# Will this change to a Trainium2 kernel pass its check?

The kernel runs 3 model parts in a row (mamba780, stable3, mt5d) on the 8 cores of one Trainium2 chip. It is written with Tile and Bass and kept as a source tree under src/, which a build step joins into one file. The check builds it, runs it in the instruction-level simulator with the race detector on, and compares the outputs with a reference. The source before the change passes.

## The change

~~~diff
--- a/src/schedule.py
+++ b/src/schedule.py
@@ -21,10 +21,12 @@
     m = mamba_plan.Weights(core)
     m_out = mamba_out.Output(core, m)
     s = stable_plan.Weights(core)
-    for i in range(3):
-        s.load(i)
     kt = stable_keys.Transposer(core)
-    for i in range(6):
+    s.load(0)
+    kt.load(0)
+    s.load(1)
+    s.load(2)
+    for i in range(1, 6):
         kt.load(i)
     s.load_small(core)
     t_gains = mt5_plan.Gains(core)
@@ -35,18 +37,18 @@
     m_out.send(*mamba.front(core, m, early))
     folded.begin()
     folded.tile(0)
+    kt.pump(CHUNK)
     y0 = m_out.finish()
     folded.tile(1)
     folded.tile(2)
     folded.rows()
-    kt.pump(CHUNK)
     folded.scale_singles()
-    kt.pump(2, "a")
+    t_gains = t_gains.columns(core)
+    tab = tables.Tables(core, s)
+    kt.pump(3, "a")
     cached = stable_plan.Values(core)
     xn = norm.normalized(core, s, y0)
-    kt.pump(3, "a")
-    t_gains = t_gains.columns(core)
-    tab = tables.Tables(core, s)
+    kt.pump(2, "a")
     h = norm.transposed(core, s, xn)
     new_token = qkv.Turned(core, s, qkv.project(h, folded))
     turned = new_token.queries()
~~~

## Review

The diff reorders calls in src/schedule.py: kt.load(0) moves ahead of s.load(1), kt.pump(CHUNK) moves ahead of m_out.finish(), and t_gains.columns with tables.Tables move ahead of a kt.pump. Which calls stand around these lines, and what order do they have before the change?

~~~text
$ cat -n src/schedule.py | sed -n '1,80p'
1	from src.common.consts import Consts
2	from src.common.warm import Warmer
3	from src.handover import Handover
4	from src.mamba780 import layer as mamba
5	from src.mamba780 import outproj as mamba_out
6	from src.mamba780 import plan as mamba_plan
7	from src.mt5d import layer as mt5
8	from src.mt5d import memory as mt5_memory
9	from src.mt5d import norm as mt5_norm
10	from src.mt5d import plan as mt5_plan
11	from src.mt5d import selfattn as mt5_self
12	from src.mt5d.blocks import PAIRS, SLOTS, Heads
13	from src.stable3 import fold, norm, oproj, qkv, scores, softmax, tables, values
14	from src.stable3 import keys as stable_keys
15	from src.stable3 import plan as stable_plan
16	CHUNK = 5
17	def run(core):
18	    nc, stream = core.nc, core.stream
19	    nc.scalar.preload_act_table_set(Consts.LN_EXP)
20	    core.consts = Consts(core)
21	    m = mamba_plan.Weights(core)
22	    m_out = mamba_out.Output(core, m)
23	    s = stable_plan.Weights(core)
24	    for i in range(3):
25	        s.load(i)
26	    kt = stable_keys.Transposer(core)
27	    for i in range(6):
28	        kt.load(i)
29	    s.load_small(core)
30	    t_gains = mt5_plan.Gains(core)
31	    folded = fold.Fold(core, s)
32	    def early():
33	        s.small_vectors(core)
34	        folded.diagonals(m.acts)
35	    m_out.send(*mamba.front(core, m, early))
36	    folded.begin()
37	    folded.tile(0)
38	    y0 = m_out.finish()
39	    folded.tile(1)
40	    folded.tile(2)
41	    folded.rows()
42	    kt.pump(CHUNK)
43	    folded.scale_singles()
44	    kt.pump(2, "a")
45	    cached = stable_plan.Values(core)
46	    xn = norm.normalized(core, s, y0)
47	    kt.pump(3, "a")
48	    t_gains = t_gains.columns(core)
49	    tab = tables.Tables(core, s)
50	    h = norm.transposed(core, s, xn)
51	    new_token = qkv.Turned(core, s, qkv.project(h, folded))
52	    turned = new_token.queries()
53	    kt.pump(2, "av")
54	    new_token.keys_and_values()
55	    spread = scores.spread_queries(core, s, tab, turned, kt)
56	    out = stable_plan.Output(core)
57	    own = new_token.own_scores()
58	    sc, sm = scores.CacheScores(core, s, kt, spread), softmax.Softmax(core, s)
59	    mix = values.Mix(core, s, tab, sm.p)
60	    sc.chunk(CHUNK)
61	    sc.chunk(CHUNK)
62	    sm.row_parts(0, sc.out)
63	    sc.chunk(CHUNK)
64	    cached.load_last()
65	    out.load("near")
66	    sm.row_maximum(0, own, 2)
67	    sc.chunk()
68	    sm.exponents(0, sc.out, 3)
69	    sm.row_parts(1, sc.out)
70	    sc.chunk()
71	    sm.row_maximum(1, own, 2)
72	    sc.chunk()
73	    sm.exponents(1, sc.out, 3)
74	    sm.row_parts(2, sc.out)
75	    mix.group_total(0)
76	    mix.chunk(0, cached)
77	    sm.row_maximum(2, own, 2)
78	    mix.chunk(1, cached)
79	    handover = Handover(core, s)
80	    sm.exponents(2, sc.out, 3)
~~~

The lines show run: stable_keys.Transposer is built at line 26, and in the old order kt.pump(CHUNK) follows folded.rows() and m_out.finish(). The name stable_keys in the diff comes from src/stable3/keys.py. Where does Transposer place its tiles, and what does pump write?

~~~text
$ cat -n src/stable3/keys.py | sed -n '1,80p'
1	from src.common.transpose import transpose
2	from src.common.types import BF, P
3	from src.stable3 import config as c
4	from src.stable3 import plan
5	PER_BANK = 8
6	CHUNK_BLOCKS = plan.CHUNK // 2 * c.BLOCKS
7	UNITS = c.PAIRS * c.BLOCKS // PER_BANK
8	PER_CHUNK = CHUNK_BLOCKS // PER_BANK
9	class Transposer:
10	    BEFORE, BESIDE = (0, 1, 6, 7), (0, 1, 4, 7)
11	    def __init__(self, core):
12	        self.core, self.keys = core, plan.Keys(core)
13	        self.done, self.chunks = 0, []
14	        self.load = self.keys.load
15	    def block(self, pair, k):
16	        i = pair * c.BLOCKS + k
17	        assert i < self.done * PER_BANK, "this block has not been transposed"
18	        return self.chunks[i // CHUNK_BLOCKS][:, i % CHUNK_BLOCKS, :]
19	    def pump(self, units, engines="vavav", banks=BEFORE):
20	        for n in range(min(units, UNITS - self.done)):
21	            self._step(self.done, engines[n % len(engines)], banks[self.done % len(banks)])
22	            self.done += 1
23	    def _bank(self, b):
24	        return self.core.arena.bank(b, [P, PER_BANK, P], BF, name=f"s_kt{self.done}bank{b}")
25	    def _step(self, unit, engine, bank):
26	        ps = self._bank(bank)
27	        self._fill(unit)(ps)
28	        self._empty(unit)(self.core.nc.scalar if engine == "a" else self.core.nc.vector, ps)
29	    def _fill(self, unit):
30	        chunk, at = divmod(unit * PER_BANK, CHUNK_BLOCKS)
31	        if at == 0:
32	            self.chunks.append(self.keys.transposed_chunk(chunk))
33	        flat = self.keys.raw[chunk][:].rearrange("p b f -> p (b f)")
34	        def fill(ps):
35	            for j in range(PER_BANK):
36	                last = transpose(self.core, ps[:, j, :], flat[:, (at + j) * P : (at + j + 1) * P])
37	            return last
38	        return fill
39	    def _empty(self, unit):
40	        chunk, at = divmod(unit * PER_BANK, CHUNK_BLOCKS)
41	        dst = self.chunks[chunk][:, at : at + PER_BANK, :]
42	        scalar = self.core.nc.scalar
43	        return lambda engine, ps: (engine.copy if engine is scalar else engine.tensor_copy)(dst, ps[:])
~~~

keys.py shows pump writing by default arena banks 0, 1, 6, 7 (lines 10, 19 and 24), load being plan.Keys.load, and the chunks coming from transposed_chunk. The calls plan.Keys and plan.Weights lead to src/stable3/plan.py. Where do the key and weight tiles sit?

~~~text
$ cat -n src/stable3/plan.py | sed -n '1,80p'
1	from src.common import stream, vectors
2	from src.common.types import BF, F32, P
3	from src.common.vectors import rows_of
4	from src.stable3 import config as c
5	CHUNK = 16
6	class Weights:
7	    def __init__(self, core):
8	        self.core, self.width = core, 3 * c.COLS
9	        region = core.arena.region("wqkv")
10	        self.small = core.arena.region("l2")
11	        self.late = core.arena.region("l2b")
12	        self.tiles, self.at = [], {}
13	        for i, (first, count) in enumerate(c.TILES):
14	            blocks = list(range(first, first + count))
15	            blocks += [k + c.KX for k in blocks if k + c.KX < c.KD]
16	            self.at.update({k: (i, n) for n, k in enumerate(blocks)})
17	            size = len(blocks) * self.width
18	            t = region.tile([P, size + 8], BF, name=f"s_wqkv{i}")
19	            core.nc.vector.memset(t[:, size:], 0.0)
20	            self.tiles.append(t)
21	    def load(self, i):
22	        t, (first, count) = self.tiles[i], c.TILES[i]
23	        parts = []
24	        for j, n in enumerate("qkv"):
25	            src = self.core.ins["stable3_w_" + n]
26	            for at, start in ((0, first),) + (((count, first + c.KX),) if first + c.KX < c.KD else ()):
27	                rows = stream.rows_by_block(src[start * P : (start + count) * P, :], P)
28	                dst = t[:, at * self.width : (at + count) * self.width].rearrange("p (k c) -> p k c", k=count)
29	                parts.append((dst[:, :, j * c.COLS : (j + 1) * c.COLS], rows))
30	        self.core.stream.load(t, *parts)
31	    def blocks_of(self, tile):
32	        return [k for k, (i, _) in self.at.items() if i == tile]
33	    def columns(self, k, first, last):
34	        tile, n = self.at[k]
35	        return self.tiles[tile][:, n * self.width + first : n * self.width + last]
36	    def load_small(self, core):
37	        ins, small = core.ins, core.consts.keep
38	        self.rows = small.tile([2 * c.KD, P], BF, name="s_rows")
39	        for i, n in enumerate(("g_a", "b_a")):
40	            stream.small(core, self.rows[i * c.KD : (i + 1) * c.KD, :], rows_of(ins["stable3_" + n]), "gpsimd")
41	        self.angle_row = small.tile([1, 2 * c.HALF], BF, name="s_anglerow")
42	        for i, n in enumerate(("cos", "sin")):
43	            stream.small(core, self.angle_row[:, i * c.HALF : (i + 1) * c.HALF], ins["stable3_" + n][:, :], "gpsimd")
44	    def small_vectors(self, core):
45	        nc, t = core.nc, core.consts.keep.tile
46	        ps = vectors.columns(core, self.rows, 1, "s_rowps")
47	        self.gains, self.gains32 = t([P, 2, c.KD], BF, name="s_gains"), t([P, 2, c.KD], F32, name="s_gains32")
48	        for tile in (self.gains, self.gains32):
49	            nc.vector.tensor_copy(tile[:].rearrange("p i k -> p (i k)"), ps[:])
50	        ps = vectors.on_all_partitions(core, self.angle_row, c.B, 1, "s_angleps")
51	        self.angles = t([c.B, 2, c.HALF], F32, name="s_angles")
52	        nc.vector.tensor_copy(self.angles[:].rearrange("b i e -> b (i e)"), ps[:])
53	def cache_view(cache, first, count):
54	    return cache[first : first + count].rearrange("b h (p s) e -> (h p) b (s e)", s=c.SLO)
55	SLOT = CHUNK * c.SLO * c.E * 2
56	class Keys:
57	    def __init__(self, core):
58	        self.core, self.at = core, core.arena.region("kt").at
59	        self.raw = []
60	        for i in range(c.B // CHUNK):
61	            t = core.arena.place(self.at + (i + 1) * SLOT, [P, CHUNK, c.SLO * c.E], BF, f"s_kin{i}")
62	            self.raw.append(t)
63	    def load(self, i):
64	        t = self.raw[i]
65	        self.core.stream.load(t, (t[:], cache_view(self.core.ins["stable3_k_past"], i * CHUNK, CHUNK)))
66	    def transposed_chunk(self, i):
67	        return self.core.arena.place(self.at + i * SLOT, [P, CHUNK // 2 * c.BLOCKS, P], BF, f"s_kt{i}")
68	class Values:
69	    def __init__(self, core):
70	        self.core, self.chunks = core, []
71	        region = core.arena.region("vc")
72	        for _ in range(c.B // CHUNK - 1):
73	            self._load(region)
74	    def load_last(self):
75	        self._load(self.core.arena.region("vlast"))
76	    def _load(self, region):
77	        i = len(self.chunks)
78	        t = region.tile([P, CHUNK, c.SLO * c.E], BF, name=f"s_v{i}")
79	        self.core.stream.load(t, (t[:], cache_view(self.core.ins["stable3_v_past"], i * CHUNK, CHUNK)))
80	        self.chunks.append(t)
~~~

keys.py line 24 shows each PSUM tile of pump taken from core.arena.bank, which is likely in src/common/arena.py beside the consts and transpose modules. How does bank place a new tile in the same bank as an earlier one?

~~~text
$ cat -n src/common/arena.py | sed -n '1,80p'
1	from src.common.types import BF, BYTES, F32
2	BANK = 2048
3	SBUF_PLAN = {
4	    "kt": (0, 71_680),
5	    "vc": (71_680, 51_200),
6	    "vlast": (61_440, 10_240),
7	    "l1": (71_680, 51_200),
8	    "wqkv": (122_880, 38_496),
9	    "so": (122_880, 20_480),
10	    "l2b": (143_360, 17_920),
11	    "mw": (161_376, 33_952),
12	    "l2": (161_376, 33_952),
13	    "keep": (195_328, 17_248),
14	    "tw": (0, 61_440),
15	    "tm": (71_680, 51_200),
16	    "l3": (161_376, 33_952),
17	}
18	def size_of(shape, dtype):
19	    need = BYTES[dtype]
20	    for n in shape[1:]:
21	        need *= n
22	    return -(-need // 32) * 32
23	class Region:
24	    def __init__(self, arena, name):
25	        self.arena, self.name = arena, name
26	        self.at, self.size = SBUF_PLAN[name]
27	        self.end = self.at + self.size
28	    def tile(self, shape, dtype=BF, name=None):
29	        need = size_of(shape, dtype)
30	        assert self.at + need <= self.end, f"region {self.name} is full at {name}: {need} > {self.end - self.at}"
31	        offset, self.at = self.at, self.at + need
32	        return self.arena.place(offset, shape, dtype, name)
33	class Arena:
34	    def __init__(self, sbuf, psum):
35	        self.sbuf, self.psum = sbuf, psum
36	        self.places = {}
37	    def region(self, name):
38	        return Region(self, name)
39	    def place(self, offset, shape, dtype, name):
40	        self.places[name] = (offset, size_of(shape, dtype))
41	        return self.sbuf.tile(list(shape), dtype, offset=offset, name=name)
42	    def over(self, old, shape, dtype=BF, name=None):
43	        at, size = self.places[old]
44	        assert size_of(shape, dtype) <= size, f"{name} does not fit over {old}"
45	        return self.place(at, shape, dtype, name)
46	    def bank(self, first, shape, dtype=F32, name=None):
47	        return self.psum.tile(list(shape), dtype, offset=first * BANK, name=name)
~~~

plan.py line 67 puts transposed chunk i at slot i and line 61 puts raw i at slot i+1; arena.py line 47 fixes PSUM offsets by bank number. The hazards are banks 0, 1, 6, 7 against accumulators alive across folded.tile and m_out.finish, the stream load order and the engine order. Which banks does the Fold class in src/stable3/fold.py, imported by schedule.py, hold?

~~~text
$ cat -n src/stable3/fold.py | sed -n '1,80p'
1	from src.common.matmul import BankGroup
2	from src.common.types import ALU, BF, P
3	from src.stable3 import config as c
4	HALF = 3 * c.COLS // 2
5	BLOCK = 120
6	BLOCKS = 2 * HALF // BLOCK
7	PAIRS = (2, 6)
8	class Fold:
9	    def __init__(self, core, w):
10	        self.core, self.w, self.turn = core, w, 0
11	    def diagonals(self, spare):
12	        self.diag = spare.tile([P, c.KD, P], BF, name="s_gaindiag")
13	        gains = self.w.gains[:, 0, :].unsqueeze(2).to_broadcast([P, c.KD, P])
14	        self.core.nc.gpsimd.affine_select(
15	            out=self.diag[:], in_=gains, pattern=[[0, c.KD], [-1, P]], compare_op=ALU.is_equal, fill=0.0, base=0, channel_multiplier=1
16	        )
17	        self.parts = spare.tile([P, 2, BLOCKS], BF, name="s_biasparts")
18	    def begin(self):
19	        nc, bank = self.core.nc, self.core.arena.bank
20	        self.ps, self.columns = bank(4, [P, 2, 512], name="s_qkvps"), bank(0, [P, BLOCKS], name="s_biasps")
21	        self.halves = [BankGroup(nc, BLOCKS + c.KX) for _ in range(2)]
22	        self.bias = BankGroup(nc, c.KD * BLOCKS)
23	    def add(self, half, lhsT, k):
24	        self.halves[half](self.ps[:, half, :HALF], lhsT, self.w.columns(k, half * HALF, (half + 1) * HALF))
25	    def tile(self, i):
26	        for k in self.w.blocks_of(i):
27	            if k >= c.KX:
28	                continue
29	            twins = [k, k + c.KX] if k + c.KX < c.KD else [k]
30	            for j in twins:
31	                for m in range(BLOCKS):
32	                    self.bias(self.columns[:, m : m + 1], self.w.columns(j, m * BLOCK, m * BLOCK + P), self.w.gains[:, 1, j : j + 1])
33	            if len(twins) == 2:
34	                self._scale(k, twins)
35	    def scale_singles(self):
36	        for k in range(c.KD - c.KX, c.KX):
37	            own = self.w.columns(k, 0, 2 * HALF)
38	            self.core.nc.vector.tensor_scalar(own, own, self.w.gains32[:, 0, k : k + 1], None, op0=ALU.mult)
39	    def _scale(self, k, twins):
40	        nc, own = self.core.nc, self.w.columns(k, 0, 2 * HALF)
41	        ps = self.core.arena.bank(PAIRS[self.turn % 2], [P, 2, 512], name=f"s_foldps{k}")
42	        for half in range(2):
43	            for n, j in enumerate(twins):
44	                cols = self.w.columns(j, half * HALF, (half + 1) * HALF)
45	                nc.tensor.matmul(ps[:, half, :HALF], lhsT=self.diag[:, j, :], rhs=cols, start=n == 0, stop=n == 1)
46	        (nc.vector.tensor_copy if self.turn % 2 else nc.scalar.copy)(own.rearrange("p (i f) -> p i f", i=2), ps[:, :, :HALF])
47	        self.turn += 1
48	    def rows(self):
49	        nc, parts, ident = self.core.nc, self.parts, self.core.consts.ident
50	        nc.vector.tensor_copy(parts[:, 0, :], self.columns[:])
51	        nc.vector.scalar_tensor_tensor(parts[:, 1, :], parts[:, 0, :], -1.0, self.columns[:], op0=ALU.mult, op1=ALU.add)
52	        for m in range(BLOCKS):
53	            half, first = divmod(m * BLOCK, HALF)
54	            for i in range(2):
55	                column = parts[:BLOCK, i, m : m + 1].to_broadcast([BLOCK, P])
56	                self.halves[half](self.ps[:, half, first : first + BLOCK], column, ident[:BLOCK, :BLOCK])
~~~

fold.py line 20 puts s_biasps in bank 0 at begin; line 32 accumulates in it in each tile(i), and lines 50-51 read it in rows. After the change pump's first unit asks for bank 0 between tile(0) and tile(1). How does the Tile library treat a tile placed at an offset where an older tile is still used later?

~~~text
$ grep -rnE 'overlap|offset: |released|evict|deadlock|stale' lib/concourse
(library or docs, not printed)
~~~

The result showed deadlock reports in lib/concourse/tile_scheduler.py lines 95-172, including slot waits, but not how a tile placed by offset meets an older one. The docs pages on Tile are the next source, from the name psum.tile with offset in arena.py line 47. Which page states that rule for tiles at overlapping offsets?

~~~text
$ grep -rnE 'overlap|offset=|releas' docs
(library or docs, not printed)
~~~

The page docs/trainium-docs/programming-models/02-tile.md, lines 48-61, was found to describe placing by offset, tiles that may overlap, and a first write that waits for earlier tiles. Which users does that wait cover when the older tile is used again after the newer tile's first write?

~~~text
$ cat -n docs/trainium-docs/programming-models/02-tile.md | sed -n '44,95p'
(library or docs, not printed)
~~~

02-tile.md lines 48-66 showed that the first write to a tile is held until every earlier-written tile sharing its bytes has been used for the last time. Pump unit 0 in bank 0 is therefore held until s_biasps is done with in rows. Whether this is a cycle depends on issue order: does the kernel pin program order, or use dependency exemptions, anywhere in src?

~~~text
$ grep -rnE 'manual_schedule|tile_critical|add_manual_dep|no_dep|TileContext|psum_pool|tile_pool|sbuf_pool|\.psum|priority|scheduling|Arena\(|reuse_waits|in_order' src
src/main.py:32:    with tc.sbuf_pool(name="arena", bufs=1) as sbuf, tc.psum_pool(name="banks", bufs=1) as psum:
src/main.py:33:        core = Core(tc, ins, outs, Arena(sbuf, psum))
src/main.py:35:        with tc.manual_schedule():
src/common/arena.py:35:        self.sbuf, self.psum = sbuf, psum
src/common/arena.py:47:        return self.psum.tile(list(shape), dtype, offset=first * BANK, name=name)
src/common/stream.py:37:        with self.core.tc.tile_critical(done=values):
~~~

The grep of src found one manual_schedule, at src/main.py line 35, and no manual dependency or no-dependency call. SKILL.md line 167 tied tc.manual_schedule to the order chosen by the scheduler. Does the 02-tile.md page, whose rule on offsets is read, say that manual_schedule keeps each engine in program order?

~~~text
$ grep -rnE manual_schedule docs/trainium-docs/programming-models/02-tile.md
(library or docs, not printed)
~~~

The accesses themselves stay open: fold.py line 32 calls a BankGroup from src/common/matmul.py and keys.py line 36 calls transpose from src/common/transpose.py. Which engine do those two issue on, and how many tiles do the TILES of src/stable3 hold?

~~~text
$ grep -rnE 'def transpose|nc\.tensor\.(transpose|matmul)|self\.nc\.tensor|class BankGroup|TILES =|^ *(KX|KD|BLOCKS|PAIRS|COLS|B)\b.*=' src
src/stable3/norm.py:22:def transposed(core, w, xn):
src/stable3/config.py:2:B = 96
src/stable3/config.py:8:COLS = HEADS * E
src/stable3/config.py:9:KD = 20
src/stable3/config.py:10:KX = 12
src/stable3/config.py:11:TILES = ((0, 4), (4, 4), (8, 4))
src/stable3/config.py:15:PAIRS = B // 2
src/stable3/config.py:16:BLOCKS = 5
src/stable3/plan.py:66:    def transposed_chunk(self, i):
src/stable3/fold.py:6:BLOCKS = 2 * HALF // BLOCK
src/stable3/fold.py:7:PAIRS = (2, 6)
src/stable3/fold.py:45:                nc.tensor.matmul(ps[:, half, :HALF], lhsT=self.diag[:, j, :], rhs=cols, start=n == 0, stop=n == 1)
src/stable3/scores.py:12:        nc.tensor.matmul(ps[:], lhsT=tables.spread_block(k), rhs=turned[:], start=True, stop=True)
src/stable3/softmax.py:23:        nc.tensor.matmul(flat, lhsT=self.part[:, bs], rhs=self.core.consts.ident[:], start=True, stop=True)
src/stable3/softmax.py:30:        nc.tensor.transpose(ps[:], self.wide[bs, :, :].rearrange("b n s -> b (n s)"), core.consts.ident[bs, bs])
src/stable3/oproj.py:26:            self.core.nc.tensor.matmul(self.ps[:], lhsT=lhsT, rhs=rhs, start=True, stop=False)
src/stable3/oproj.py:28:            self.core.nc.tensor.matmul(self.ps[:], lhsT=head(self.mixes, h), rhs=self.out.far[:, h, :], start=False, stop=h == self.heads - 1)
src/mamba780/mix.py:8:    nc.tensor.matmul(ps[:], lhsT=putget[:, 0, :], rhs=putget[:, 1, :], start=True, stop=True)
src/mamba780/mix.py:34:        nc.tensor.matmul(ps[rows, h // 2, :], lhsT=values[:, h, :], rhs=weights[:, h, :], start=True, stop=True)
src/mamba780/mix.py:52:        core.nc.tensor.matmul(total[:], lhsT=squares[:, m, :], rhs=core.consts.ones[:, :1], start=m == 0, stop=m == c.VB - 1)
src/mamba780/config.py:4:KD = D // P
src/mamba780/config.py:15:COLS = D // CORES
src/mamba780/inproj.py:6:def transposed_input(core, w, g_a):
src/common/transpose.py:1:def transpose(core, out, in_):
src/common/transpose.py:4:    return core.nc.tensor.transpose(out, in_, ident[:n, :n])
src/common/transpose.py:5:def transpose_blocks(core, out, src, blocks):
src/common/warm.py:2:COLS = 512
src/common/warm.py:10:            self.core.nc.tensor.matmul(self.out[:, :cols], lhsT=zeros[:, :P], rhs=zeros[:, :cols], start=True, stop=True)
src/common/vectors.py:12:    core.nc.tensor.matmul(ps[:], lhsT=core.consts.ones[:1, :partitions], rhs=row[:], start=True, stop=True)
src/common/matmul.py:1:class BankGroup:
src/common/matmul.py:6:        return self.nc.tensor.matmul(out, lhsT=lhsT, rhs=rhs, start=first, stop=self.done == self.total, skip_group_check=True)
src/common/matmul.py:9:        nc.tensor.matmul(out, lhsT=lhsT, rhs=rhs, start=i == 0, stop=i == len(pairs) - 1)
src/common/norms.py:11:    nc.tensor.matmul(out_psum, lhsT=core.consts.ones32[:n, : out_psum.shape[0]], rhs=diag, start=True, stop=True)
src/mt5d/norm.py:33:        nc.tensor.matmul(ps[:], lhsT=core.consts.ones[:], rhs=squares[:, j, :], start=j == 0, stop=j == c.KD - 1)
src/mt5d/config.py:5:KD = D // P
src/mt5d/config.py:17:COLS = D // CORES
src/mt5d/memory.py:5:def transposed(core, w):
src/mt5d/attention.py:11:            core.nc.tensor.matmul(ps[:, s, :], lhsT=weight[:, first : first + P], rhs=h[:, j, :], start=j == 0, stop=j == c.KD - 1)
src/mt5d/blocks.py:28:PAIRS = Blocks(P, 6, 1, 2, (((0, 64), (64, 64)),))
~~~

02-tile.md line 184 says manual_schedule without engines keeps the written order on each engine; matmul.py line 6 and transpose.py line 4 issue on nc.tensor; config.py line 11 gives three TILES. Main.py line 35, found by the src grep, opens manual_schedule. Does schedule.run lie inside that region?

~~~text
$ cat -n src/main.py | sed -n '24,50p'
24	        "mt5d_w_k": cols,
25	        "mt5d_w_v": cols,
26	        "mt5d_w_gate": cols,
27	        "mt5d_w_up": cols,
28	        "mt5d_w_down": cols,
29	    }
30	def tile_stack_mamba780_stable3_mt5d_kernel(tc, ins, outs):
31	    nc = tc.nc
32	    with tc.sbuf_pool(name="arena", bufs=1) as sbuf, tc.psum_pool(name="banks", bufs=1) as psum:
33	        core = Core(tc, ins, outs, Arena(sbuf, psum))
34	        core.stream = Stream(core)
35	        with tc.manual_schedule():
36	            schedule.run(core)
~~~

The result shows that run lies inside manual_schedule (main.py lines 35-36), so each engine keeps the written order. The bank 0 hazard is therefore decided on read lines. The new stream load order, the banks used by m_out.finish and the move of t_gains.columns and tables.Tables stay open. Does the check report the cycle on bank 0?

## Verdict

1. The change puts kt.pump(CHUNK) after folded.tile(0), ahead of m_out.finish, folded.tile(1), tile(2) and rows. It also moves kt.load(0), t_gains.columns and tables.Tables.
2. Bank 0: fold.py line 20 places s_biasps there in begin. Line 32 accumulates into it in every tile(i), and lines 50-51 read it in rows.
3. keys.py lines 10 and 21 give pump's unit 0 bank 0, placed by offset through arena.py line 47. Before, schedule.py called pump at line 42, after rows at line 41, so the last use of s_biasps was already issued.
4. Now unit 0's transpose is the first write of an overlapping tile. 02-tile.md line 48 makes it wait for the last use of s_biasps, which is in rows.
5. main.py lines 35-36 call schedule.run in manual_schedule; line 184 of that page keeps each engine in written order. The transpose (transpose.py line 4) and the BankGroup matmuls (matmul.py line 6) are both on nc.tensor. The transpose stands ahead of tile(1)'s matmuls, and rows reads their sums after them. The transpose waits for rows, which waits behind the transpose: a cycle.
6. Bank 6 is also shared with s_foldps (fold.py line 41), but each such tile is copied out at line 46 within _scale, so the waits there end.
7. Open: the stream order of kt.load(0), banks inside m_out.finish, and the bank use of columns and Tables. These weigh less than the cycle in step 5, which likely stops the build.

Forecast: deadlock.

## The check

~~~text
tile_stack_mamba780_stable3_mt5d.py: 45 modules, 1716 lines
E   concourse.bass_interp.DeadlockException: Deadlock detected!
E   Tile s_v0_1035 (needed by I-2937, InstRemoteWaitInc from src/common/stream.py:37) is waiting for a slot of tag 'offset=71680 bytes=10240 bufs=1 align_bytes=32' of pool 'arena' (bufs=1); live tiles on the bytes of that tag's free slots: m_every_199, m_x_128.
E   Tile s_kt0bank0_766 (needed by I-768, InstMatmult from src/common/transpose.py:4) is waiting for a slot of tag 'offset=0 bytes=2048 bufs=1 align_bytes=32' of pool 'banks' (bufs=1); all of that tag's slots are held by s_biasps_677.
E   If the tiles on a line above must be live at the same time, raise bufs= for their tag or give some of them another tag.
E   If tiles on the same bytes must be live at the same time, give one of them other bytes, for example with offset= or a larger ring window.
Core 0 deadlocked waiting for tile slot s_v0_1035 (space=SB, bytes=1310720, tag=Some("offset=71680 bytes=10240 bufs=1 align_bytes=32_arena_95")) in I-2937
Core 0 deadlocked waiting for tile slot s_kt0bank0_766 (space=PSUM, bytes=262144, tag=Some("offset=0 bytes=2048 bufs=1 align_bytes=32_banks_98")) in I-768
(cores stuck: [0]; every core's waits and its program are in check.log)
1 failed
~~~

## Finding the cause

The message shows a scheduler deadlock: s_kt0bank0 wants bank 0, held by s_biasps, and s_v0 is stuck at bytes of m_every and m_x. The s_kt0bank0 line confirms bank 0; the s_v0 line is likely downstream or a second cycle. Which banks does each arena.bank call of src name, so that a free one can be chosen?

~~~text
$ grep -rnE 'bank\(|banks=|\.over\(|m_every|m_x\b' src
src/stable3/norm.py:28:        ps = core.arena.bank(bank, [P, blocks, P], BF, name=f"s_xt{bank}")
src/stable3/values.py:13:        self.total = core.arena.bank(5, [P, c.HEADS, c.B], name="s_lps")
src/stable3/values.py:15:        self.folded = core.arena.over("s_qspread", [P, c.PAIRS, parts, c.HEADS], BF, name="s_pv")
src/stable3/values.py:31:        self.sums = core.arena.bank(0, [P, c.PAIRS, 2, c.HEADS], name="s_ops")
src/stable3/values.py:38:        ps = core.arena.bank((4, 7, 2)[i % 3], [P, PAIRS_A_CHUNK, parts, c.HEADS], name=f"s_pvps{i}")
src/stable3/tables.py:23:        ps = core.arena.bank(1, [P, c.BLOCKS, c.E], BF, name="s_tableps")
src/stable3/fold.py:20:        self.ps, self.columns = bank(4, [P, 2, 512], name="s_qkvps"), bank(0, [P, BLOCKS], name="s_biasps")
src/stable3/fold.py:41:        ps = self.core.arena.bank(PAIRS[self.turn % 2], [P, 2, 512], name=f"s_foldps{k}")
src/stable3/scores.py:10:        kt.pump(1, banks=kt.BEFORE)
src/stable3/scores.py:11:        ps = core.arena.bank(3 - k % 2, [P, c.PAIRS, 2, c.HEADS], name=f"s_qsps{k}")
src/stable3/scores.py:30:            self.ps = self.core.arena.bank(5 + bank, [P, PAIRS_A_BANK, c.COMBOS, c.HEADS], name=f"s_sps{bank}")
src/stable3/softmax.py:21:        ps = self.core.arena.bank(bank, [c.B, c.HEADS, c.SHI], name=f"s_maxps{g}")
src/stable3/softmax.py:29:        ps = core.arena.bank(bank, [P, GROUP], BF, name=f"s_maxrow{g}")
src/stable3/qkv.py:33:        ps = core.arena.bank(2, [c.E, c.HEADS, c.B], BF, name="s_qtps")
src/stable3/oproj.py:11:    ps = core.arena.bank(5, [P, c.NEAR], name="s_nearps")
src/stable3/oproj.py:24:            self.ps = self.core.arena.bank(0, [P, c.FAR], name="s_farps")
src/stable3/keys.py:19:    def pump(self, units, engines="vavav", banks=BEFORE):
src/stable3/keys.py:23:    def _bank(self, b):
src/stable3/keys.py:24:        return self.core.arena.bank(b, [P, PER_BANK, P], BF, name=f"s_kt{self.done}bank{b}")
src/stable3/keys.py:26:        ps = self._bank(bank)
src/mamba780/mix.py:7:    ps = core.arena.bank(6, [P, c.T], name="m_linkps")
src/mamba780/mix.py:14:    ps = core.arena.bank(2, [P, c.VB, P], BF, name="m_valps")
src/mamba780/mix.py:31:    ps = core.arena.bank(3, [P, c.VB, c.T], name="m_mixps")
src/mamba780/mix.py:50:    total = core.arena.bank(2, [P, 1], name="m_sqps")
src/mamba780/inproj.py:10:        ps = a.bank(bank, [P, count, c.T], BF, name=f"m_xt{bank}")
src/mamba780/inproj.py:23:    ps = a.bank(6, [P, c.T], F32, name="m_rps")
src/mamba780/inproj.py:31:        self.ps = core.arena.bank(bank, [P, blocks, c.T], F32, name=name)
src/mamba780/decay.py:8:    ps = core.arena.bank(6, [P, c.HEADS], F32, name="m_dtps")
src/mamba780/decay.py:23:    ps = a.bank(6, [P, c.HEADS], F32, name="m_runps")
src/mamba780/decay.py:29:        ps = a.bank(bank, [P, len(heads), c.T], F32, name=f"m_runb{bank}")
src/mamba780/plan.py:11:        self.x = acts.tile([P, c.D], BF, name="m_x")
src/mamba780/vectors.py:23:        ps = core.arena.bank(7, [P, c.HEADS, c.KD], BF, name="m_wdtps")
src/mamba780/conv.py:20:    ps = core.arena.bank(bank, [P, len(blocks), c.T], name=f"m_conv{bank}")
src/mamba780/outproj.py:13:        self.every = w.acts.tile([P, CORES, BLOCK], BF, name="m_every")
src/mamba780/outproj.py:20:            ps = core.arena.bank(4 + b, [P, PER_BANK], name=f"m_yps{b}")
src/mamba780/outproj.py:35:        ps = core.arena.bank(1, [P, c.COLS], name="m_ysum")
src/common/warm.py:6:        self.out = core.arena.bank(bank, [P, COLS], F32, name="warm_" + name)
src/common/arena.py:46:    def bank(self, first, shape, dtype=F32, name=None):
src/common/vectors.py:7:    ps = core.arena.bank(bank, [P, n + n % 2], BF, name=name)
src/common/vectors.py:11:    ps = core.arena.bank(bank, [partitions, row.shape[1]], name=name)
(59 lines in all)
~~~

The list shows banks 4-5 for s_qkvps, 0 for s_biasps, 2-3 and 6-7 for s_foldps, 1 for m_ysum at src/mamba780/outproj.py line 35, and m_every written or placed at its line 13. Where does finish use m_ysum, m_every and m_x, and does it put PE work after the pump?

~~~text
$ cat -n src/mamba780/outproj.py | sed -n '1,60p'
1	from concourse import bass
2	from src.common import norms
3	from src.common.exchange import BY_RECEIVER, Exchange
4	from src.common.matmul import chain
5	from src.common.types import ALU, AX, BF, CORES, F32, P
6	from src.mamba780 import config as c
7	from src.mamba780.mix import square_sums
8	PER_BANK = 2 * c.COLS
9	BLOCK = c.COLS + 2
10	class Output:
11	    def __init__(self, core, w):
12	        self.core, self.w = core, w
13	        self.every = w.acts.tile([P, CORES, BLOCK], BF, name="m_every")
14	        self.y0 = core.consts.keep.tile([P, c.D + c.TWICE], BF, name="y0")
15	        self.exchange = Exchange(core, self.every[:], self.y0[:, : c.D].rearrange("p (r f) -> p r f", r=CORES))
16	    def send(self, gained, squares):
17	        core, nc = self.core, self.core.nc
18	        own = self.w.acts.tile([P, CORES, BLOCK], BF, name="m_parts")
19	        for b in range(c.D // PER_BANK):
20	            ps = core.arena.bank(4 + b, [P, PER_BANK], name=f"m_yps{b}")
21	            cols = slice(b * PER_BANK, (b + 1) * PER_BANK)
22	            chain(nc, ps[:], [(gained[:, m, :], self.w.w_o[:, m, cols]) for m in range(c.VB)])
23	            if b == 1:
24	                sums = square_sums(core, self.w, squares)
25	                nc.vector.tensor_copy(own[:, :, c.COLS :], sums[:].unsqueeze(1).to_broadcast([P, CORES, 2]))
26	            src = ps[:].rearrange("p (s f) -> p s f", s=2)
27	            (nc.scalar.copy if b % 2 else nc.vector.tensor_copy)(own[:, 2 * b : 2 * b + 2, : c.COLS], src)
28	        self.exchange.send(own[:].rearrange("p s f -> p (s f)"), patterns=[BY_RECEIVER])
29	    def finish(self):
30	        core, w, every, y0 = self.core, self.w, self.every, self.y0
31	        nc, t = core.nc, w.acts.tile
32	        total, r = t([P, 1], F32, name="m_total"), t([P, 1], F32, name="m_r2")
33	        nc.vector.tensor_reduce(total[:], every[:, :, c.COLS :], axis=AX.XY, op=ALU.add)
34	        norms.inv_root(core, r[:], total[:], c.INNER, c.EPS)
35	        ps = core.arena.bank(1, [P, c.COLS], name="m_ysum")
36	        chain(nc, ps[:], [(core.consts.ident[:], every[:, k, : c.COLS]) for k in range(CORES)])
37	        y = t([P, c.COLS], BF, name="m_y")
38	        mine = w.x[:, bass.ds(core.pid * c.COLS, c.COLS)]
39	        nc.vector.scalar_tensor_tensor(y[:], ps[:], r[:], mine, op0=ALU.mult, op1=ALU.add)
40	        self.exchange.send(y[:])
41	        nc.gpsimd.dma_start(out=core.outs[0][:, :], in_=y0[:, : c.D])
42	        nc.gpsimd.tensor_copy(y0[:, c.D :], y0[:, : c.TWICE])
43	        return y0
~~~

Warm.py line 6 places a warm_ tile in a bank passed by its caller, and schedule.py line 2 imports Warmer. Which banks do Warmer's callers use?

~~~text
$ grep -rnE 'Warmer|\.pump\(|warm\(|warm_' src
src/stable3/scores.py:10:        kt.pump(1, banks=kt.BEFORE)
src/stable3/scores.py:34:                self.kt.pump(1, "av"[self.kt.done % 2], self.kt.BESIDE)
src/mamba780/layer.py:2:from src.common.warm import Warmer
src/mamba780/layer.py:9:    warm = Warmer(core, 0, "front")
src/schedule.py:2:from src.common.warm import Warmer
src/schedule.py:40:    kt.pump(CHUNK)
src/schedule.py:48:    kt.pump(3, "a")
src/schedule.py:51:    kt.pump(2, "a")
src/schedule.py:55:    kt.pump(2, "av")
src/schedule.py:104:    Warmer(core, 7, "mixes").run(8)
src/schedule.py:110:    Warmer(core, 7, "x2").run(6)
src/schedule.py:119:    Warmer(core, 7, "qkv").run(6)
src/common/warm.py:3:class Warmer:
src/common/warm.py:6:        self.out = core.arena.bank(bank, [P, COLS], F32, name="warm_" + name)
~~~

Stream.py line 37 holds the tile_critical that the s_v0 line of the message names, and the change moved kt.load(0) ahead of s.load(1) on it. How does Stream order its loads, and could the s_v0 wait be a cycle of its own?

~~~text
$ cat -n src/common/stream.py | sed -n '1,70p'
1	from concourse import bass
2	from src.common.types import BF, BYTES, P
3	DEPTH = 6
4	PIECE = 400_000
5	LONGEST = 2560
6	def rows_by_block(src, width):
7	    return src.rearrange("(j p) c -> p j c", p=width)
8	def columns(src, core, first, step, width):
9	    return src[:, bass.ds(core.pid * step + first, width)]
10	def small(core, dst, src, engine="scalar"):
11	    return getattr(core.nc, engine).dma_start(out=dst, in_=src)
12	def pieces(dst, src):
13	    size = dst.shape[0] * BYTES[dst.dtype]
14	    for n in dst.shape[1:]:
15	        size *= n
16	    blocks = dst.shape[1] if len(dst.shape) > 2 else 1
17	    parts = min(blocks, -(-size // PIECE))
18	    if parts == 1:
19	        return [(dst, src)]
20	    rows = [slice(blocks * i // parts, blocks * (i + 1) // parts) for i in range(parts)]
21	    return [(dst[:, r, :], src[:, r, :]) for r in rows]
22	class Stream:
23	    def __init__(self, core):
24	        self.core = core
25	        self.sems = [core.tc.alloc_semaphore(f"stream{i}") for i in range(DEPTH)]
26	        self.next = 0
27	    def load(self, tile, *loads):
28	        todo = [piece for dst, src in loads for piece in pieces(dst, src)]
29	        done, count = {}, {}
30	        for _ in todo:
31	            sem = self.sems[self.next % DEPTH]
32	            self.next += 1
33	            count[sem.num] = count.get(sem.num, 0) + 16
34	            done[sem.num] = sem
35	        values = {(sem, count[num]): [tile] for num, sem in done.items()}
36	        sync, seen = self.core.nc.sync, {}
37	        with self.core.tc.tile_critical(done=values):
38	            first = self.next - len(todo)
39	            for i, (dst, src) in enumerate(todo):
40	                sem = self.sems[(first + i) % DEPTH]
41	                if seen.get(sem.num):
42	                    sync.wait_ge(sem, seen[sem.num])
43	                seen[sem.num] = seen.get(sem.num, 0) + 16
44	                sync.dma_start(out=dst, in_=src, max_dma_last_dim=LONGEST).then_inc(sem, 16)
45	    def hold(self, tile):
46	        sync = self.core.nc.sync
47	        sync.keepalive_nop([sync.lower_ap(tile[:])])
48	class Pieces:
49	    def __init__(self, core, region, blocks, per_tile, cols, name):
50	        self.core, self.per_tile = core, per_tile
51	        self.tiles = [region.tile([P, per_tile, cols], BF, name=f"{name}{i}") for i in range(blocks // per_tile)]
52	    def load(self, src, first=0, last=None):
53	        for i, tile in list(enumerate(self.tiles))[first:last]:
54	            rows = src[i * self.per_tile * P : (i + 1) * self.per_tile * P, :]
55	            self.core.stream.load(tile, (tile[:], rows_by_block(rows, P)))
56	    def block(self, k, first, last):
57	        return self.tiles[k // self.per_tile][:, k % self.per_tile, first:last]
~~~

finish reads m_every and m_x (outproj.py lines 33-39) behind the held pump in order, so the s_v0 wait is likely downstream. schedule.py builds tables.Tables before normalized now. What do tables.py's bank 1 tile and SBUF tiles depend on, and is bank 1 emptied within the constructor?

~~~text
$ cat -n src/stable3/tables.py | sed -n '1,50p'
1	from src.common.transpose import transpose
2	from src.common.types import ALU, BF, F32, P
3	from src.stable3 import config as c
4	class Tables:
5	    def __init__(self, core, w):
6	        nc, ident, small = core.nc, core.consts.ident, w.small
7	        grid = small.tile([P, c.BLOCKS, c.COMBOS], F32, name="s_grid")
8	        nc.gpsimd.memset(grid[:], 1.0)
9	        steps = [[P, c.BLOCKS], [-c.E, c.COMBOS]]
10	        nc.gpsimd.affine_select(out=grid[:], in_=grid[:], pattern=steps, compare_op=ALU.is_ge, fill=0.0, base=0, channel_multiplier=1)
11	        steps = [[-P, c.BLOCKS], [c.E, c.COMBOS]]
12	        nc.gpsimd.affine_select(
13	            out=grid[:], in_=grid[:], pattern=steps, compare_op=ALU.is_ge, fill=0.0, base=c.E - 1, channel_multiplier=-1
14	        )
15	        self.holds = small.tile([P, len(c.PARTS)], F32, name="s_holds")
16	        for k in range(c.BLOCKS):
17	            combos = c.combos(k)
18	            nc.gpsimd.tensor_copy(self.holds[:, c.FIRST_PART[k] : c.FIRST_PART[k + 1]], grid[:, k, combos[0] : combos[-1] + 1])
19	        self.spread = small.tile([c.E, c.COMBOS, c.E], BF, name="s_spread")
20	        nc.gpsimd.tensor_copy(self.spread[:], ident[: c.E, : c.E].unsqueeze(1).to_broadcast([c.E, c.COMBOS, c.E]))
21	        self.fold = small.tile([P, c.BLOCKS, P], BF, name="s_fold")
22	        nc.gpsimd.memset(self.fold[:], 0.0)
23	        ps = core.arena.bank(1, [P, c.BLOCKS, c.E], BF, name="s_tableps")
24	        for k in range(c.BLOCKS):
25	            transpose(core, ps[:, k, :], self.spread_block(k))
26	        nc.scalar.copy(self.fold[:, :, : c.E], ps[:])
27	    def spread_block(self, k):
28	        return self.spread[:].rearrange("e c f -> e (c f)")[:, k * P : (k + 1) * P]
~~~

norm.normalized still stands between two pumps, and norm.transposed places s_xt tiles at line 28. Does norm.py hold a bank or an SBUF region that the moved Tables or the pump would meet?

~~~text
$ cat -n src/stable3/norm.py | sed -n '1,45p'
1	from src.common import norms
2	from src.common.transpose import transpose_blocks
3	from src.common.types import ALU, BF, F32, P
4	from src.stable3 import config as c
5	PIECE = 512
6	def normalized(core, w, y0):
7	    nc, t = core.nc, w.small.tile
8	    flat = y0[:, : c.D - c.TWICE]
9	    pieces = c.D // PIECE
10	    stats = t([P, pieces, 6], F32, name="s_stats")
11	    own = flat.shape[1] // PIECE
12	    for i in range(own):
13	        nc.vector.bn_stats(stats[:, i, :], flat[:, i * PIECE : (i + 1) * PIECE])
14	    nc.vector.tensor_copy(stats[:, own:, :], stats[:, : pieces - own, :])
15	    moments = t([P, 2], F32, name="s_moments")
16	    nc.vector.bn_aggr(moments[:], stats[:].rearrange("p a b -> p (a b)"))
17	    r = t([P, 1], F32, name="s_r")
18	    norms.inv_root(core, r[:], moments[:, 1:2], 1, c.EPS)
19	    out = t([P, flat.shape[1]], BF, name="s_xn")
20	    nc.vector.tensor_scalar(out[:], flat, moments[:, 0:1], r[:], op0=ALU.subtract, op1=ALU.mult)
21	    return out
22	def transposed(core, w, xn):
23	    nc, size = core.nc, c.KX * c.B
24	    h = w.small.tile([P, size + P - c.B], BF, name="s_h")
25	    nc.gpsimd.memset(h[:, size:], 0.0)
26	    by_block = h[:, :size].rearrange("p (k b) -> p k b", k=c.KX)
27	    for first, blocks, bank in ((0, 8, 2), (8, 4, 3)):
28	        ps = core.arena.bank(bank, [P, blocks, P], BF, name=f"s_xt{bank}")
29	        transpose_blocks(core, ps, xn, range(first, first + blocks))
30	        nc.vector.tensor_copy(by_block[:, first : first + blocks, :], ps[:, :, c.FIRST :])
31	    return h
~~~

The message names s_kt0bank0 and s_biasps, and s_v0 with m_every and m_x. check.log holds the whole output of the run. Which instructions does it show waiting on the tensor queue behind I-768?

~~~text
$ grep -rnE 'I-768|s_biasps|m_every|s_kt0bank0' check.log
2:Core 0, ins I-769, InstMatmult from src/common/transpose.py:4 deadlocked waiting for instruction I-768, InstMatmult from src/common/transpose.py:4 to start in instruction I-769
4:Core 0, ins I-770, InstMatmult from src/common/transpose.py:4 deadlocked waiting for instruction I-768, InstMatmult from src/common/transpose.py:4 to start in instruction I-770
6:Core 0, ins I-771, InstMatmult from src/common/transpose.py:4 deadlocked waiting for instruction I-768, InstMatmult from src/common/transpose.py:4 to start in instruction I-771
8:Core 0, ins I-772, InstMatmult from src/common/transpose.py:4 deadlocked waiting for instruction I-768, InstMatmult from src/common/transpose.py:4 to start in instruction I-772
12:Core 0, ins I-773, InstMatmult from src/common/transpose.py:4 deadlocked waiting for instruction I-768, InstMatmult from src/common/transpose.py:4 to start in instruction I-773
17:Core 0, ins I-774, InstMatmult from src/common/transpose.py:4 deadlocked waiting for instruction I-768, InstMatmult from src/common/transpose.py:4 to start in instruction I-774
23:Core 0, ins I-775, InstMatmult from src/common/transpose.py:4 deadlocked waiting for instruction I-768, InstMatmult from src/common/transpose.py:4 to start in instruction I-775
30:Core 0, ins I-776, InstTensorCopy from src/stable3/keys.py:43 deadlocked waiting for instruction I-768, InstMatmult from src/common/transpose.py:4 to complete in instruction I-776
152:Core 0, ins I-808, InstMatmult from src/common/transpose.py:4 deadlocked waiting for instruction I-768, InstMatmult from src/common/transpose.py:4 to start in instruction I-808
153:Core 0, ins I-809, InstMatmult from src/common/transpose.py:4 deadlocked waiting for instruction I-768, InstMatmult from src/common/transpose.py:4 to start in instruction I-809
155:Core 0, ins I-810, InstMatmult from src/common/transpose.py:4 deadlocked waiting for instruction I-768, InstMatmult from src/common/transpose.py:4 to start in instruction I-810
158:Core 0, ins I-811, InstMatmult from src/common/transpose.py:4 deadlocked waiting for instruction I-768, InstMatmult from src/common/transpose.py:4 to start in instruction I-811
162:Core 0, ins I-812, InstMatmult from src/common/transpose.py:4 deadlocked waiting for instruction I-768, InstMatmult from src/common/transpose.py:4 to start in instruction I-812
168:Core 0, ins I-813, InstMatmult from src/common/transpose.py:4 deadlocked waiting for instruction I-768, InstMatmult from src/common/transpose.py:4 to start in instruction I-813
174:Core 0, ins I-814, InstMatmult from src/common/transpose.py:4 deadlocked waiting for instruction I-768, InstMatmult from src/common/transpose.py:4 to start in instruction I-814
181:Core 0, ins I-815, InstMatmult from src/common/transpose.py:4 deadlocked waiting for instruction I-768, InstMatmult from src/common/transpose.py:4 to start in instruction I-815
[cut]
~~~

The message names I-768, the first transpose of pump, waiting for the bank 0 slot, and s_biasps as its holder. Banks 1, 6 and 7 have other users named in the bank list, but each that was read is emptied before or after the pump. Does moving this pump off bank 0 remove the cycle, and the s_v0 wait with it?

The message names s_kt0bank0 (I-768, transpose.py line 4), waiting for bank 0, whose slot s_biasps holds. fold.py line 20 places s_biasps there; line 32 accumulates into it in tile(0), tile(1) and tile(2), and rows reads it at lines 50-51. The change moved kt.pump(CHUNK) to src/schedule.py line 40, between tile(0) and the later of those uses, and keys.py lines 10 and 21 give unit 0 bank 0. Under manual_schedule (main.py line 35) the transpose precedes tile(1)'s matmuls on nc.tensor, so it waits for readers that need matmuls behind it. The s_v0 wait likely follows: outproj.py lines 33-39 read m_every and m_x, and line 36's matmuls stand behind the pump too.

~~~diff
--- a/src/schedule.py
+++ b/src/schedule.py
@@ -37,7 +37,7 @@
     m_out.send(*mamba.front(core, m, early))
     folded.begin()
     folded.tile(0)
-    kt.pump(CHUNK)
+    kt.pump(CHUNK, banks=(1, 6, 7))
     y0 = m_out.finish()
     folded.tile(1)
     folded.tile(2)
~~~

The kernel likely builds and passes. Units 0 to 4 take banks 1, 6, 7, 1, 6, so none meets s_biasps in bank 0 or s_qkvps in bank 4. The s_foldps pair at bank 6 and m_ysum at bank 1 wait for copies that do not depend on them. The s_v0 wait should vanish too.

~~~text
tile_stack_mamba780_stable3_mt5d.py: 45 modules, 1716 lines
Relative error of output 0 in the simulator: 4.538e-03
Relative error of output 1 in the simulator: 5.551e-03
Relative error of output 2 in the simulator: 8.415e-03
1 passed
~~~

## Why

In src/stable3/fold.py, begin places s_biasps in bank 0, each tile(i) accumulates into it on nc.tensor, and rows reads the sums. The change put kt.pump(CHUNK) between folded.tile(0) and folded.tile(1), and its unit 0, s_kt0bank0, also took bank 0. Under manual_schedule its first transpose, I-768, waited for the slot that s_biasps held, while the tile(1) matmuls whose sums rows reads stood behind it on nc.tensor; Tile's scheduler reported a deadlock at the build. Giving this pump banks 1, 6 and 7, with the other moves left in place, made the check pass. The s_v0 wait went with the same edit; the runs do not isolate its path.

Here a pump unit in bank 0 between uses of s_biasps failed, while pumping after rows, or before its last uses on banks 1, 6 and 7, held.

Read before the verdict: src/schedule.py:1-80, src/stable3/keys.py:1-80, src/stable3/plan.py:1-80, src/common/arena.py:1-80, src/stable3/fold.py:1-80, docs/trainium-docs/programming-models/02-tile.md:44-95, src/main.py:24-50.
